# Will this change to a Trainium2 kernel pass its check?

The kernel runs 3 model parts in a row (unet, rnnt, qwen05) on the 8 cores of one Trainium2 chip. It is written with Tile and Bass and kept as a source tree under src/, which a build step joins into one file. The check builds it, runs it in the instruction-level simulator with the race detector on, and compares the outputs with a reference. The source before the change passes.

## The change

~~~diff
--- a/src/common/attend.py
+++ b/src/common/attend.py
@@ -11,7 +11,7 @@
     values: list
     bias: object
     out: object
-def run(k, s, items, p, pt, soft, mask, scores, turns, outs, at, lag, by_act=lambda n: n % 3 != 1, beside=lambda s, step, late: None):
+def run(k, s, items, p, pt, soft, mask, scores, turns, outs, at, lag, by_act=lambda n: n % 3 != 1, fill=None, beside=lambda s, step, late: None):
     nc, banks = k.nc, k.arena.banks
     total = len(items)
     scored, peaks, exps, turned, copied, inverse, mixed, done = ([None] * total for _ in range(8))
@@ -42,6 +42,8 @@
             tiles, w = len(it.values), soft[0:rows, n, :]
             if n >= 2 and turns == outs:
                 s.pe.wait(s.dve, done[n - 2])
+            for _ in range(fill[1] if fill and n == 0 else 0):
+                nc.tensor.matmul(banks(turns[1]), lhsT=k.c.ident[:], rhs=fill[0][:, 0:512], start=True, stop=True)
             s.pe.wait(s.act, exps[n])
             turned[n] = s.pe.up(turn.blocks(k, bank, [p[n % len(p)][0:rows, r * 128 : r * 128 + 128] for r in range(tiles)], rows))
             s.dve.wait(s.act, exps[n])
@@ -55,6 +57,8 @@
             ps, w = banks(outs[n % 2])[0:rows, at : at + 64], soft[0:rows, n, :]
             if n >= 2 and turns != outs:
                 s.pe.wait(s.dve, done[n - 2])
+            for _ in range(fill[2] if fill and n else 0):
+                nc.tensor.matmul(banks(outs[n % 2])[:, 64:512], lhsT=k.c.ident[:], rhs=fill[0][:, 0:448], start=True, stop=True)
             s.pe.wait(*copied[n])
             mixed[n] = s.pe.up(matmul.accumulate(k, ps, ((pt[n % 2][:, r * rows : r * rows + rows], v) for r, v in enumerate(it.values))))
             s.dve.wait(s.pe, mixed[n])
--- a/src/common/stream.py
+++ b/src/common/stream.py
@@ -48,6 +48,9 @@
                     self.queue.dma_start(out=load.out, in_=load.source).then_inc(sem, 16)
                 counts[sem] = counts.get(sem, 0) + 16 * len(group)
                 done[(sem, counts[sem])] = [t[:] for t in {load.tensor.name: load.tensor for load in group}.values()]
+    def pause(self):
+        with self.tc.tile_critical(done={}):
+            self.queue.wait_ge(self.gate, self.opened)
     def beside(self, loads):
         tensors = {load.tensor.name: load.tensor for load in loads}.values()
         with self.tc.tile_critical(done={(self.landed, 16 * len(loads)): [t[:] for t in tensors]}):
--- a/src/qwen05/config.py
+++ b/src/qwen05/config.py
@@ -9,7 +9,8 @@
 HID = 608
 HT = ((0, 128), (128, 128), (256, 128), (384, 128), (512, 96))
 EPS = 1e-6
-FILL = 8
+FILL = 14
+STEP_FILL = (2, 1)
 ROW, MIX, PART, LANES = 0, 1, 2, 4
 OUT = 8
 FIRST = 640
--- a/src/qwen05/fold.py
+++ b/src/qwen05/fold.py
@@ -12,6 +12,8 @@
         for i in range(2):
             for b in range(2):
                 mm = k.nc.tensor.matmul(h.x[b], lhsT=self.p.fold[:, i, :], rhs=h.parts[i][:, cols[b]], start=False, stop=True, skip_group_check=True)
+                if self.last and i == b == 0:
+                    k.stream.open(mm)
         s.pe.up(mm)
         if self.last:
             for b, (line, copy) in enumerate(((s.dve, k.nc.vector.tensor_copy), (s.act, k.nc.scalar.copy))):
--- a/src/qwen05/heads.py
+++ b/src/qwen05/heads.py
@@ -3,7 +3,7 @@
 from src.qwen05 import config as cf
 class Heads(order.Stage):
     def __init__(self, k, p, h, w, norm=None, behind=False):
-        self.k, self.p, self.h, self.layer, self.norm, self.behind = k, p, h, w.layer, norm, behind
+        self.k, self.p, self.h, self.w, self.norm, self.behind = k, p, h, w, norm, behind
     def items(self):
         p, h, out = self.p, self.h, []
         for n in range(4):
@@ -12,12 +12,12 @@
             keys = [(0, cf.HALF * f.g, f.k[rows, :]) for f in p.halves[: h.g]] + [(0, cf.HALF * h.g, h.k[rows, 0:own])]
             values = [p.halves[r // 2].v[:, r % 2, rows] for r in range(t + 1)]
             q = h.q[rows, t % 2 * 128 : t % 2 * 128 + 128]
-            out.append(attend.Item(q=q, keys=keys, shape=(1, 128 * (t + 1)), masked=True, values=values, bias=p.bv[:, self.layer, rows], out=h.mix[t % 2][:, rows]))
+            out.append(attend.Item(q=q, keys=keys, shape=(1, 128 * (t + 1)), masked=True, values=values, bias=p.bv[:, self.w.layer, rows], out=h.mix[t % 2][:, rows]))
         return out
     def uses(self):
         k, p, h = self.k, self.p, self.h
         psum, known = k.arena.over(0, 2, 4, 6), [x for f in p.halves[: h.g + 1] for x in (f.k, f.v)]
-        parts = dict(pe=[h.q, *known, p.mask, k.c.ident, *p.p, *p.pt, *psum], act=[*psum, h.soft, *p.p, *p.pt], dve=[*psum, h.soft, *p.pt, p.bv])
+        parts = dict(pe=[h.q, self.w.v, *known, p.mask, k.c.ident, *p.p, *p.pt, *psum], act=[*psum, h.soft, *p.p, *p.pt], dve=[*psum, h.soft, *p.pt, p.bv])
         for line, tensors in (self.norm.uses() if self.norm else {}).items():
             parts[line] = parts.get(line, []) + tensors
         return parts
@@ -32,8 +32,9 @@
             if (step, late) in steps:
                 norm.step(s, steps[step, late])
         scores = [k.arena.pairs[x][:, b : b + 1, :] for x in (0, 3) for b in range(2)]
+        fill = (self.w.v[:].rearrange("p t c -> p (t c)"), *cf.STEP_FILL)
         by_act = (lambda n: n % 2 == 1) if norm else (lambda n: n > 1)
-        done = attend.run(k, s, self.items(), p.p, p.pt, h.soft, p.mask[:], scores, (4, 5), (2, 0), 0, 3, by_act, beside)
+        done = attend.run(k, s, self.items(), p.p, p.pt, h.soft, p.mask[:], scores, (4, 5), (2, 0), 0, 3, by_act, fill, beside)
         for t in range(2):
             s.finished(s.dve, done[3 - 2 * t], h.mix[t])
     def send(self):
--- a/src/schedule.py
+++ b/src/schedule.py
@@ -60,6 +60,7 @@
         k.store(0, u.slots, range(6))
         qwen_norm.first(k, q, r.yrows, r)
         qwen_layer.run(k, q, w, in_qwen)
+        k.stream.pause()
         for h in q.halves:
             k.store(2, h.slots, h.tiles)
 
~~~

## Review

Nothing has been printed yet beyond the diff. The diff adds filler matmuls inside the run function of src/common/attend.py, writing banks(turns[1]) and banks(outs[n % 2]) columns 64 to 512. Which waits precede those two places, and which instructions read or write the same banks around them?

~~~text
$ cat -n src/common/attend.py | sed -n '1,80p'
1	from typing import NamedTuple
2	from concourse import mybir
3	from src.common import matmul
4	from src.common import turn
5	ALU, ACTF, AX = mybir.AluOpType, mybir.ActivationFunctionType, mybir.AxisListType
6	class Item(NamedTuple):
7	    q: object
8	    keys: list
9	    shape: tuple
10	    masked: bool
11	    values: list
12	    bias: object
13	    out: object
14	def run(k, s, items, p, pt, soft, mask, scores, turns, outs, at, lag, by_act=lambda n: n % 3 != 1, beside=lambda s, step, late: None):
15	    nc, banks = k.nc, k.arena.banks
16	    total = len(items)
17	    scored, peaks, exps, turned, copied, inverse, mixed, done = ([None] * total for _ in range(8))
18	    for step in range(total + lag + 1):
19	        n = step
20	        if n < total:
21	            it, ps, rows = items[n], scores[n % len(scores)], items[n].q.shape[1]
22	            (count, width), w = it.shape, soft[0:rows, n, :]
23	            view = ps[0:rows, 0:count, 0:width]
24	            for x, (b, first, keys) in enumerate(it.keys):
25	                more = it.masked and x == len(it.keys) - 1
26	                mm = nc.tensor.matmul(ps[0:rows, b, first : first + keys.shape[1]], lhsT=it.q, rhs=keys, start=True, stop=not more)
27	            if it.masked:
28	                mm = nc.tensor.matmul(ps[:, 0, width - 128 : width], lhsT=k.c.ident[:], rhs=mask, start=False, stop=True)
29	            scored[n] = s.pe.up(mm)
30	            s.dve.wait(s.pe, scored[n])
31	            peaks[n] = s.dve.up(nc.vector.tensor_reduce(out=w[:, 0:1], in_=view, axis=AX.XY, op=ALU.max, negate=True))
32	            beside(s, step, False)
33	            s.act.wait(s.dve, peaks[n])
34	            if n >= len(p):
35	                s.act.wait(s.pe, turned[n - len(p)])
36	            out = p[n % len(p)][0:rows, 0 : width * count].rearrange("p (b c) -> p b c", c=width)
37	            exps[n] = s.act.up(nc.scalar.activation(out=out, in_=view, func=ACTF.Exp, bias=w[:, 0:1], scale=1.0, accum_out=w[:, 1:2]))
38	        beside(s, step, True)
39	        n = step - lag
40	        if 0 <= n < total:
41	            it, bank, rows = items[n], banks(turns[n % 2]), items[n].q.shape[1]
42	            tiles, w = len(it.values), soft[0:rows, n, :]
43	            if n >= 2 and turns == outs:
44	                s.pe.wait(s.dve, done[n - 2])
45	            s.pe.wait(s.act, exps[n])
46	            turned[n] = s.pe.up(turn.blocks(k, bank, [p[n % len(p)][0:rows, r * 128 : r * 128 + 128] for r in range(tiles)], rows))
47	            s.dve.wait(s.act, exps[n])
48	            inverse[n] = s.dve.up(nc.vector.reciprocal(w[:, 2:3], w[:, 1:2]))
49	            line, copy = (s.act, nc.scalar.copy) if by_act(n) else (s.dve, nc.vector.tensor_copy)
50	            line.wait(s.pe, turned[n])
51	            copied[n] = line, line.up(copy(pt[n % 2][:, 0 : tiles * rows], turn.view(bank, 128, tiles * rows)))
52	        n = step - lag - 1
53	        if n >= 0:
54	            it, rows = items[n], items[n].q.shape[1]
55	            ps, w = banks(outs[n % 2])[0:rows, at : at + 64], soft[0:rows, n, :]
56	            if n >= 2 and turns != outs:
57	                s.pe.wait(s.dve, done[n - 2])
58	            s.pe.wait(*copied[n])
59	            mixed[n] = s.pe.up(matmul.accumulate(k, ps, ((pt[n % 2][:, r * rows : r * rows + rows], v) for r, v in enumerate(it.values))))
60	            s.dve.wait(s.pe, mixed[n])
61	            s.dve.wait(s.dve, inverse[n])
62	            done[n] = s.dve.up(nc.vector.scalar_tensor_tensor(out=it.out, in0=ps, scalar=w[:, 2:3], in1=it.bias, op0=ALU.mult, op1=ALU.add))
63	    return done
~~~

In src/common/attend.py line 57 waits on done[n - 2] for n of 2 or more and line 45 on exps[n]; turn 0 has no done wait because line 43 asks for n of 2 or more, and the later turn blocks have none here because src/qwen05/heads.py passes turns (4, 5) and outs (2, 0). The beside hook at lines 32 and 38 may use the same banks. Following the heads.py hunk: which tiles and norm steps does the hook run alongside the fillers?

~~~text
$ cat -n src/qwen05/heads.py | sed -n '1,60p'
1	from src.common import attend
2	from src.common import order
3	from src.qwen05 import config as cf
4	class Heads(order.Stage):
5	    def __init__(self, k, p, h, w, norm=None, behind=False):
6	        self.k, self.p, self.h, self.layer, self.norm, self.behind = k, p, h, w.layer, norm, behind
7	    def items(self):
8	        p, h, out = self.p, self.h, []
9	        for n in range(4):
10	            j, t = n % 2, h.tiles[1 - n // 2]
11	            rows, own = slice(j * cf.HEAD, (j + 1) * cf.HEAD), 128 * (t % 2 + 1)
12	            keys = [(0, cf.HALF * f.g, f.k[rows, :]) for f in p.halves[: h.g]] + [(0, cf.HALF * h.g, h.k[rows, 0:own])]
13	            values = [p.halves[r // 2].v[:, r % 2, rows] for r in range(t + 1)]
14	            q = h.q[rows, t % 2 * 128 : t % 2 * 128 + 128]
15	            out.append(attend.Item(q=q, keys=keys, shape=(1, 128 * (t + 1)), masked=True, values=values, bias=p.bv[:, self.layer, rows], out=h.mix[t % 2][:, rows]))
16	        return out
17	    def uses(self):
18	        k, p, h = self.k, self.p, self.h
19	        psum, known = k.arena.over(0, 2, 4, 6), [x for f in p.halves[: h.g + 1] for x in (f.k, f.v)]
20	        parts = dict(pe=[h.q, *known, p.mask, k.c.ident, *p.p, *p.pt, *psum], act=[*psum, h.soft, *p.p, *p.pt], dve=[*psum, h.soft, *p.pt, p.bv])
21	        for line, tensors in (self.norm.uses() if self.norm else {}).items():
22	            parts[line] = parts.get(line, []) + tensors
23	        return parts
24	    def emit(self, s):
25	        k, p, h, norm = self.k, self.p, self.h, self.norm
26	        for line, n in h.ready if self.behind else ():
27	            s.pe.wait(line, n)
28	        steps = {(0, False): 1, (1, True): 2} if norm else {}
29	        if norm:
30	            norm.step(s, 0)
31	        def beside(s, step, late):
32	            if (step, late) in steps:
33	                norm.step(s, steps[step, late])
34	        scores = [k.arena.pairs[x][:, b : b + 1, :] for x in (0, 3) for b in range(2)]
35	        by_act = (lambda n: n % 2 == 1) if norm else (lambda n: n > 1)
36	        done = attend.run(k, s, self.items(), p.p, p.pt, h.soft, p.mask[:], scores, (4, 5), (2, 0), 0, 3, by_act, beside)
37	        for t in range(2):
38	            s.finished(s.dve, done[3 - 2 * t], h.mix[t])
39	    def send(self):
40	        k, h = self.k, self.h
41	        if self.norm:
42	            self.norm.send()
43	        k.x.scatter([(h.lane + cf.MIX, h.mixes[16 * t : 16 * t + 16, :, :], h.mix[t][:]) for t in (1, 0)], "R (S s) d -> S s R d")
~~~

In src/qwen05/heads.py lines 28 to 33 the norm runs step 0 before attention, step 1 at (0, False) and step 2 at (1, True); the fillers start with the first turn at attention step 3. The norm comes from the class that src/qwen05/norm.py defines, likely, by its name in the schedule hunk. Which banks and waits do its steps use, and does any access outlast the steps?

~~~text
$ cat -n src/qwen05/norm.py | sed -n '1,80p'
1	from concourse import mybir
2	from src.common import order
3	from src.common import roots
4	from src.common import turn
5	from src.qwen05 import config as cf
6	ALU, ACTF = mybir.AluOpType, mybir.ActivationFunctionType
7	class Norm:
8	    def __init__(self, k, p, h, gain, bank):
9	        self.k, self.p, self.h, self.gain, self.bank = k, p, h, gain, bank
10	    def uses(self):
11	        k, h, psum = self.k, self.h, self.k.arena.over(self.bank)
12	        return dict(pe=[h.h, k.c.ident, *psum], act=[h.bank, h.sq, h.norm, h.h], dve=[h.bank, h.norm, h.h, self.p.cols, *psum], pool=[h.norm, k.c.neg_half])
13	    def step(self, s, step):
14	        v, h, n = self.k.nc.vector, self.h, self.h.norm
15	        if step == 0:
16	            s.act.wait(s.pe, s.pe.n)
17	            s.dve.wait(s.act, s.act.up(self.k.nc.scalar.activation(
18	                out=h.sq[h.span, :], in_=h.both, func=ACTF.Square, scale=cf.C**-0.5, accum_out=n[h.span, 0:1])))
19	            for b in range(2):
20	                s.dve.up(v.tensor_copy(n[h.rows[b], 1:2], n[h.rows[1 - b], 0:1]))
21	            s.dve.own()
22	            s.pool.wait(s.dve, s.dve.up(v.tensor_scalar(
23	                out=n[h.span, 2:3], in0=n[h.span, 0:1], scalar1=n[h.span, 1:2], scalar2=cf.EPS, op0=ALU.add, op1=ALU.add)))
24	            self.rooted = roots.inverse(self.k, s, n[h.span, 3:4], n[h.span, 2:3], h.span.start)
25	        elif step == 1:
26	            s.dve.wait(s.pool, self.rooted)
27	            s.act.wait(s.pool, self.rooted)
28	            scale = [n[rows, 3:4] for rows in h.rows]
29	            self.scaled = [(s.dve, s.dve.up(v.tensor_scalar_mul(h.h[:, 0 : cf.WIDE], h.x[0], scale[0])))]
30	            self.scaled.append((s.act, s.act.up(self.k.nc.scalar.activation(out=h.h[:, cf.WIDE :], in_=h.x[1], func=ACTF.Copy, scale=scale[1]))))
31	        elif step == 2:
32	            for line, count in self.scaled:
33	                s.pe.wait(line, count)
34	            ps = self.k.arena.banks(self.bank)
35	            s.dve.wait(s.pe, s.pe.up(turn.blocks(self.k, ps, [h.h[:, t * 128 : t * 128 + 128] for t in range(cf.KT)], cf.ROWS)))
36	            ps = turn.view(ps, 128, cf.KT * cf.ROWS).rearrange("p (k s) -> p k s", s=cf.ROWS)
37	            gain = self.p.gains[:, self.gain, :].unsqueeze(2).broadcast_to([128, cf.KT, cf.ROWS])
38	            s.finished(s.dve, s.dve.up(v.tensor_tensor(out=h.cols[:], in0=ps, in1=gain, op=ALU.mult)), h.cols)
39	    def send(self):
40	        send(self.k, self.h)
41	def send(k, h, hold=False):
42	    k.x.gather([(h.lane + cf.ROW, h.ht[:].rearrange("p r k s -> p r (k s)"), h.cols[:].rearrange("p k s -> p (k s)"))], "R p f -> S p R f", hold)
43	def first(k, p, rows, work):
44	    nc, v, n, twice = k.nc, k.nc.vector, work.w, slice(0, cf.C - cf.FIRST)
45	    psum = k.arena.over(2)
46	    pe = [rows, work.scaled, k.c.ident, *psum, *k.arena.over(cf.X)]
47	    with order.section(k, act=[rows, work.sq, n], pe=pe, dve=[rows, work.sq, work.scaled, n, p.cols, *psum], pool=[n, k.c.neg_half]) as s:
48	        s.act.up(nc.scalar.activation(out=work.sq[:, twice.stop :], in_=rows[:, twice.stop :], func=ACTF.Square, scale=cf.C**-0.5, accum_out=n[:, 0:1]))
49	        s.dve.up(v.scalar_tensor_tensor(out=work.sq[:, twice], in0=rows[:, twice], scalar=2.0 / cf.C, in1=rows[:, twice], op0=ALU.mult, op1=ALU.mult, accum_out=n[:, 1:2]))
50	        s.dve.wait(s.act, s.act.n)
51	        s.dve.own()
52	        s.pool.wait(s.dve, s.dve.up(v.tensor_scalar(out=n[:, 2:3], in0=n[:, 0:1], scalar1=n[:, 1:2], scalar2=cf.EPS, op0=ALU.add, op1=ALU.add)))
53	        for h in p.halves:
54	            mine = k.c.ident[0:64, 32 * h.g : 32 * h.g + 32]
55	            for b, at, part in ((0, 0, slice(0, cf.WIDE)), (1, 0, slice(cf.WIDE, cf.FIRST)), (1, cf.FIRST - cf.WIDE, twice)):
56	                out = h.x[b][:, at : at + part.stop - part.start]
57	                s.pe.up(nc.tensor.matmul(out, lhsT=mine, rhs=rows[:, part], start=at == 0, stop=True, skip_group_check=True))
58	        s.dve.wait(s.pool, roots.inverse(k, s, n[:, 3:4], n[:, 2:3]))
59	        s.pe.wait(s.dve, s.dve.up(v.tensor_scalar_mul(work.scaled[:], rows[:], n[:, 3:4])))
60	        s.dve.wait(s.pe, s.pe.up(turn.blocks(k, k.arena.banks(2), [work.scaled[:, t * 128 : t * 128 + 128] for t in range(cf.FIRST // 128)], 64)))
61	        ps = turn.view(k.arena.banks(2), 128, cf.FIRST // 2).rearrange("p (k s) -> p k s", s=64)
62	        for h in p.halves:
63	            for lo, hi in ((0, 5), (5, 7)):
64	                gain = p.gains[:, 0, lo:hi].unsqueeze(2).broadcast_to([128, hi - lo, cf.ROWS])
65	                done = s.dve.up(v.tensor_tensor(out=h.cols[:, lo:hi, :], in0=ps[:, 0 : hi - lo, 32 * h.g : 32 * h.g + 32], in1=gain, op=ALU.mult))
66	            s.finished(s.dve, done, h.cols)
67	    for h in p.halves:
68	        send(k, h, hold=h.g == 1)
69	    k.x.gather([(cf.OUT, p.out1[t][:], rows[16 * t : 16 * t + 16, :]) for t in range(4)], "R s c -> S (R s) c")
~~~

src/qwen05/norm.py lines 31 to 38 put transposes into banks(self.bank), and DVE reads them at attention step 1; exps[0] alone would not order a step 3 filler after that read, so the bank number decides. Following Norm, Heads and the FILL constant of the diff: which bank is passed, in what order do the stages run, and where is FILL used?

~~~text
$ grep -rnE 'Norm\(|Heads\(|Fold\(|FILL|\.open\(|arena\.over\(|\.stream\b|attend\.run|cf\.X\b|order\.run' src
src/qwen05/down.py:23:                    k.stream.open(mm)
src/qwen05/norm.py:11:        k, h, psum = self.k, self.h, self.k.arena.over(self.bank)
src/qwen05/norm.py:45:    psum = k.arena.over(2)
src/qwen05/norm.py:46:    pe = [rows, work.scaled, k.c.ident, *psum, *k.arena.over(cf.X)]
src/qwen05/config.py:12:FILL = 8
src/qwen05/layer.py:16:            joined(k, Project(k, p, a, w), Heads(k, p, a, w, behind=True))
src/qwen05/layer.py:21:            joined(k, Fold(k, p, b), Heads(k, p, a, w, Norm(k, p, b, 2, BANK)))
src/qwen05/layer.py:24:        joined(k, Mixed(k, a, w), Heads(k, p, b, w, Norm(k, p, a, 2 * i + 1, BANK)))
src/qwen05/layer.py:28:        joined(k, Mixed(k, b, w), Up(k, p, a, w, LAST, Norm(k, p, b, 2 * i + 1, BANK)), Down(k, a, w))
src/qwen05/layer.py:31:        joined(k, Fold(k, p, a, last=i == 1), Up(k, p, b, w, LAST, None if i else Norm(k, p, a, 2, BANK)), Table(k, "Exp"), Down(k, b, w))
src/qwen05/layer.py:32:    joined(k, Fold(k, p, b, last=True))
src/qwen05/tables.py:23:    v, psum = k.nc.vector, k.arena.over(7)
src/qwen05/tables.py:29:    nc, v, psum = k.nc, k.nc.vector, k.arena.over(5, 6)
src/qwen05/project.py:17:        pe = [w.q, w.k, w.v, h.ht, h.vt, p.perm, k.c.ident, *h.raw, *k.arena.over(2, 4, 6)]
src/qwen05/project.py:18:        return dict(pe=pe, act=[*h.raw, p.cols, h.vt, h.v, *k.arena.over(2, 6)], dve=[*k.arena.over(4), *rope])
src/qwen05/project.py:28:                    k.stream.open(mm)
src/qwen05/plan.py:15:        [self.bank], at = k.arena.over(cf.X), 2 * cf.ROWS * g
src/qwen05/plan.py:17:        self.both, self.x = k.arena.banks(cf.X)[self.span, 0 : cf.WIDE], [k.arena.banks(cf.X)[x, 0 : cf.WIDE] for x in self.rows]
src/qwen05/mixed.py:9:        k, h, psum = self.k, self.h, self.k.arena.over(BANK)
src/qwen05/fold.py:3:class Fold(order.Stage):
src/qwen05/load.py:2:from src.common.stream import Load, whole
src/qwen05/heads.py:4:class Heads(order.Stage):
src/qwen05/heads.py:19:        psum, known = k.arena.over(0, 2, 4, 6), [x for f in p.halves[: h.g + 1] for x in (f.k, f.v)]
src/qwen05/heads.py:36:        done = attend.run(k, s, self.items(), p.p, p.pt, h.soft, p.mask[:], scores, (4, 5), (2, 0), 0, 3, by_act, beside)
src/schedule.py:19:    send = k.stream.send
src/schedule.py:34:            fill.run(k, k.arena.pairs[2], r.w_in, qwen_config.FILL)
src/schedule.py:48:    with tc.manual_schedule(), k.x.open(u.shared + q.shared):
src/schedule.py:50:        k.stream.beside(unet_load.third(k, u))
src/schedule.py:52:        unet_layer.run(k, u, in_unet, lambda: (rnnt_layer.ahead(k, r), [r.w_back, r.state0, *k.arena.over(4)]))
src/common/matmul.py:6:            k.stream.open(last)
src/common/kernel.py:13:        self.stream, self.pid = stream.Stream(self), self.nc.sync.partition_id()
src/rnnt/first.py:8:    v, psum, banks = k.nc.vector, k.arena.over(BANK), k.arena.banks
src/rnnt/first.py:22:    with order.section(k, pe=[p.seed, p.state0, p.w_back, k.c.ident, *k.arena.over(*cf.BANKS)]) as s:
src/rnnt/first.py:23:        k.stream.open(lstm.seed(k, p))
src/rnnt/config.py:12:FILL = 8
src/rnnt/lstm.py:44:    nc, v, a, psum = k.nc, k.nc.vector, k.nc.scalar, k.arena.over(*cf.BANKS)
src/rnnt/lstm.py:61:                                opened.append(k.stream.open(last))
src/rnnt/layer.py:22:        fill.emit(k, k.arena.banks(6), p.w_in, cf.FILL)
src/rnnt/up.py:7:    psum = k.arena.over(2, 4, 6)
src/rnnt/load.py:1:from src.common.stream import Load, whole
(50 lines in all)
~~~

The grep showed Norm built with the name BANK in src/qwen05/layer.py and stream.open in src/qwen05/down.py line 23, src/qwen05/project.py line 28 and src/common/matmul.py line 6; the value of BANK and the remaining order are unread, and the FILL use is at src/schedule.py line 34. Following those layer.py lines: what is BANK, in what order do the stages run, and when are weights w sent or replaced?

~~~text
$ cat -n src/qwen05/layer.py | sed -n '1,60p'
1	from src.common.order import Table, joined
2	from src.qwen05.down import Down
3	from src.qwen05.fold import Fold
4	from src.qwen05.heads import Heads
5	from src.qwen05.mixed import Mixed
6	from src.qwen05.norm import Norm
7	from src.qwen05.project import Project
8	from src.qwen05.up import Up
9	FIRST, LAST = slice(0, 3), slice(3, 5)
10	BANK = 2
11	def run(k, p, weights, during):
12	    a, b = p.halves
13	    during(0, "start")
14	    for i, w in enumerate(weights):
15	        if i == 0:
16	            joined(k, Project(k, p, a, w), Heads(k, p, a, w, behind=True))
17	            during(i, "project a")
18	        else:
19	            joined(k, Project(k, p, a, w))
20	            during(i, "project a")
21	            joined(k, Fold(k, p, b), Heads(k, p, a, w, Norm(k, p, b, 2, BANK)))
22	        joined(k, Project(k, p, b, w))
23	        during(i, "project b")
24	        joined(k, Mixed(k, a, w), Heads(k, p, b, w, Norm(k, p, a, 2 * i + 1, BANK)))
25	        k.table("Silu")
26	        joined(k, Up(k, p, a, w, FIRST))
27	        during(i, "up a")
28	        joined(k, Mixed(k, b, w), Up(k, p, a, w, LAST, Norm(k, p, b, 2 * i + 1, BANK)), Down(k, a, w))
29	        joined(k, Up(k, p, b, w, FIRST))
30	        during(i, "up b")
31	        joined(k, Fold(k, p, a, last=i == 1), Up(k, p, b, w, LAST, None if i else Norm(k, p, a, 2, BANK)), Table(k, "Exp"), Down(k, b, w))
32	    joined(k, Fold(k, p, b, last=True))
~~~

The src/common/stream.py hunk adds pause, which waits on self.gate for self.opened, and fold.py now calls open on the first matmul of each Fold built with last=True. Following that hunk: how does open count, who increments and waits on gate, and would the added increment leave any other wait reachable early or blocked?

~~~text
$ cat -n src/common/stream.py | sed -n '1,75p'
1	from typing import NamedTuple
2	from src.common.arena import BYTES
3	RING = 3
4	PIECE = 340_000
5	class Load(NamedTuple):
6	    tensor: object
7	    out: object
8	    source: object
9	def whole(tensor, source):
10	    return Load(tensor, tensor[:], source)
11	def size(load):
12	    n = BYTES[load.tensor.dtype]
13	    for x in load.out.shape:
14	        n *= x
15	    return n
16	def pieces(load):
17	    n, count = load.out.shape[1], -(-size(load) // PIECE)
18	    step = -(-n // count)
19	    return [Load(load.tensor, load.out[:, x : min(x + step, n)], load.source[:, x : min(x + step, n)]) for x in range(0, n, step)]
20	class Stream:
21	    def __init__(self, k):
22	        self.tc, self.queue = k.tc, k.nc.sync
23	        self.ring = [k.tc.alloc_semaphore(f"load{i}") for i in range(RING)]
24	        self.gate, self.opened, self.turn = k.tc.alloc_semaphore("gate"), 0, 0
25	        self.other, self.landed = k.nc.scalar, k.tc.alloc_semaphore("load_act")
26	    def open(self, inst):
27	        inst.then_inc(self.gate, 1)
28	        self.opened += 1
29	        return self.opened
30	    def send(self, groups, gates=()):
31	        gates, parts = [*gates] + [self.opened] * (len(groups) - len(gates)), []
32	        for gate, group in zip(gates, groups):
33	            if sum(size(load) for load in group) <= PIECE:
34	                parts.append((gate, group))
35	            else:
36	                parts += [(gate, [piece]) for load in group for piece in pieces(load)]
37	        done, counts, passed = {}, {}, 0
38	        with self.tc.tile_critical(done=done):
39	            for gate, group in parts:
40	                if gate > passed:
41	                    self.queue.wait_ge(self.gate, gate)
42	                    passed = gate
43	                sem = self.ring[self.turn % RING]
44	                self.turn += 1
45	                if counts.get(sem):
46	                    self.queue.wait_ge(sem, counts[sem])
47	                for load in group:
48	                    self.queue.dma_start(out=load.out, in_=load.source).then_inc(sem, 16)
49	                counts[sem] = counts.get(sem, 0) + 16 * len(group)
50	                done[(sem, counts[sem])] = [t[:] for t in {load.tensor.name: load.tensor for load in group}.values()]
51	    def beside(self, loads):
52	        tensors = {load.tensor.name: load.tensor for load in loads}.values()
53	        with self.tc.tile_critical(done={(self.landed, 16 * len(loads)): [t[:] for t in tensors]}):
54	            for load in loads:
55	                self.other.dma_start(out=load.out, in_=load.source).then_inc(self.landed, 16)
~~~

BANK is 2 in src/qwen05/layer.py line 10, and stream.py lines 26 to 29 add one to gate per open while only send waits on it. Line 57 of attend.py and the DVE copy of turn 0 come before later bank 2 writes. Heads of half b runs after during(i, "project b"), so w.v may be replaced there. What does in_qwen send at that point in src/schedule.py, and what surrounds pause?

~~~text
$ cat -n src/schedule.py | sed -n '1,75p'
1	from src.common import fill
2	from src.common.kernel import Kernel
3	from src.qwen05 import config as qwen_config
4	from src.qwen05 import layer as qwen_layer
5	from src.qwen05 import load as qwen_load
6	from src.qwen05 import norm as qwen_norm
7	from src.qwen05 import plan as qwen_plan
8	from src.qwen05 import tables as qwen_tables
9	from src.rnnt import layer as rnnt_layer
10	from src.rnnt import load as rnnt_load
11	from src.rnnt import plan as rnnt_plan
12	from src.unet import layer as unet_layer
13	from src.unet import load as unet_load
14	from src.unet import plan as unet_plan
15	def run(tc, ins, outs):
16	    k = Kernel(tc, ins, outs)
17	    u, r, q = unet_plan.Plan(k), rnnt_plan.Plan(k), qwen_plan.Plan(k)
18	    w = [qwen_plan.Weights(k, i) for i in range(2)]
19	    send = k.stream.send
20	    def in_unet(stage):
21	        if stage == "conv1":
22	            send(unet_load.second(k, u) + rnnt_load.w_in(k, r, 0, 3) + qwen_load.mixed(k, w[0], 0, 0))
23	            qwen_tables.fixed(k, q)
24	        elif stage == "norm2":
25	            qwen_tables.vectors(k, q)
26	            qwen_tables.angles(k, q)
27	            rnnt_layer.prepare(k, r)
28	        elif stage == "conv2":
29	            send(rnnt_load.w_in(k, r, 3, 5) + qwen_load.mixed(k, w[0], 0, 1))
30	        elif stage == "heads":
31	            send(unet_load.fourth(k, u) + rnnt_load.second(k, r) + rnnt_load.third(k, r))
32	    def in_qwen(i, stage):
33	        if stage == "start":
34	            fill.run(k, k.arena.pairs[2], r.w_in, qwen_config.FILL)
35	        elif i == 0 and stage == "project a":
36	            send(qwen_load.up(k, w[0], 0)[:1])
37	        elif i == 0 and stage == "project b":
38	            send(qwen_load.up(k, w[0], 0)[1:] + qwen_load.down(k, w[0], 0))
39	        elif i == 0 and stage == "up a":
40	            k.rows(1, q.out1)
41	            send(qwen_load.projections(k, w[1], 1) + qwen_load.mixed(k, w[1], 1, 0) + qwen_load.mixed(k, w[1], 1, 1))
42	        elif i == 0 and stage == "up b":
43	            send(qwen_load.up(k, w[1], 1)[:1])
44	        elif i == 1 and stage == "project a":
45	            send(qwen_load.up(k, w[1], 1)[1:])
46	        elif i == 1 and stage == "project b":
47	            send(qwen_load.down(k, w[1], 1))
48	    with tc.manual_schedule(), k.x.open(u.shared + q.shared):
49	        send(unet_load.first(k, u) + qwen_load.vectors(k, q) + rnnt_load.first(k, r))
50	        k.stream.beside(unet_load.third(k, u))
51	        k.table("Silu")
52	        unet_layer.run(k, u, in_unet, lambda: (rnnt_layer.ahead(k, r), [r.w_back, r.state0, *k.arena.over(4)]))
53	        k.table("Sigmoid")
54	        gates = rnnt_layer.steps(k, r, u.y, u.yrows, u.yout)
55	        unet_layer.send(k, u)
56	        send(rnnt_load.fourth(k, r) + qwen_load.projections(k, w[0], 0), [*gates, gates[-1]])
57	        k.table("Exp")
58	        rnnt_layer.mlp(k, r)
59	        k.x.arrive(hold=True)
60	        k.store(0, u.slots, range(6))
61	        qwen_norm.first(k, q, r.yrows, r)
62	        qwen_layer.run(k, q, w, in_qwen)
63	        for h in q.halves:
64	            k.store(2, h.slots, h.tiles)
~~~

At project b, src/schedule.py lines 37 and 38 send the rest of the up weights and the down weights of layer 0, and lines 46 and 47 the down weights of layer 1, before Heads of half b reads w.v in the changed kernel. The pause follows the last fold and precedes the final stores. src/qwen05/plan.py was printed in the grep as holding cf.X and is imported for Weights here. Where are w.v and the up and down tiles placed, do their bytes overlap, and how large is w.v?

~~~text
$ cat -n src/qwen05/plan.py | sed -n '1,80p'
1	from src.common.arena import BF16, F32
2	from src.qwen05 import config as cf
3	class Weights:
4	    def __init__(self, k, i):
5	        put = k.arena.region(f"qwen weights {i}")
6	        self.layer = i
7	        self.q, self.k, self.v = (put(f"q{i}_w{n}", [128, 7, 128], BF16) for n in "qkv")
8	        self.o = put(f"q{i}_wo", [128, 7, cf.C], BF16)
9	        self.gate, self.up = put(f"q{i}_wg", [128, 7, cf.HID], BF16), put(f"q{i}_wu", [128, 7, cf.HID], BF16)
10	        self.down = put(f"q{i}_wd", [128, 5, cf.C], BF16)
11	class Half:
12	    def __init__(self, k, put, first, shared, slots, g):
13	        self.g, self.tiles, self.lane = g, (2 * g, 2 * g + 1), cf.LANES * g
14	        name = lambda n: f"q{'ab'[g]}_{n}"
15	        [self.bank], at = k.arena.over(cf.X), 2 * cf.ROWS * g
16	        self.span, self.rows = slice(at, at + 2 * cf.ROWS), [slice(at + cf.ROWS * b, at + cf.ROWS * (b + 1)) for b in range(2)]
17	        self.both, self.x = k.arena.banks(cf.X)[self.span, 0 : cf.WIDE], [k.arena.banks(cf.X)[x, 0 : cf.WIDE] for x in self.rows]
18	        self.h, self.cols = put(name("h"), [cf.ROWS, cf.C], BF16), put(name("cols"), [128, cf.KT, cf.ROWS], BF16)
19	        self.sq, self.norm = put(name("sq"), [128, cf.WIDE], BF16), put(name("norm"), [128, 4], F32)
20	        self.ht = first(name("ht"), [128, 8, cf.KT, cf.ROWS], BF16)
21	        self.raw = [put(name(f"raw{i}"), [128, cf.HALF], BF16) for i in range(2)]
22	        self.t1 = [put(name(f"t1{i}"), [128, cf.HALF], BF16) for i in range(2)]
23	        self.t2 = [put(name(f"t2{i}"), [128, cf.HALF], BF16) for i in range(2)]
24	        self.q, self.k = put(name("q"), [128, cf.HALF], BF16), put(name("k"), [128, cf.HALF], BF16)
25	        self.vt, self.v = put(name("vt"), [128, cf.HALF], BF16), put(name("v"), [128, 2, 128], BF16)
26	        self.soft = put(name("soft"), [128, 4, 4], F32)
27	        self.mix = [put(name(f"mix{t}"), [128, 128], BF16) for t in range(2)]
28	        self.mixes, self.mixt = shared(name("mixes"), [cf.ROWS, 8, 128], BF16), put(name("mixt"), [128, 7, cf.ROWS], BF16)
29	        self.hid = put(name("hid"), [128, 5, cf.HALF], BF16)
30	        self.part = [put(name(f"part{t}"), [128, cf.C], BF16) for t in range(2)]
31	        self.parts = [shared(name(f"parts{t}"), [128, cf.C], BF16) for t in range(2)]
32	        self.slots = slots(name("slots"), [cf.ROWS, 8, cf.C], BF16)
33	        self.shared = [self.ht, self.mixes, *self.parts, self.slots]
34	class Plan:
35	    def __init__(self, k):
36	        put = k.arena.region("tables")
37	        self.mask, self.perm = put("q_mask", [128, 128], BF16), put("q_perm", [128, 128], BF16)
38	        self.same, self.fold = put("q_same", [128, 16], F32), put("q_fold", [128, 2, cf.ROWS], BF16)
39	        self.cos, self.sin = put("q_cos", [128, cf.T], BF16), put("q_sin", [128, cf.T], BF16)
40	        self.bv = put("q_bv", [128, 2, 128], BF16)
41	        self.rows, self.cols = put("q_rows", [4 + 4 * cf.KT, 128], BF16), put("q_cols", [128, 4 + 4 * cf.KT], F32)
42	        self.gains = self.cols[:, 4:].rearrange("p (n t) -> p n t", t=cf.KT)
43	        put = k.arena.region("angles")
44	        self.angles = [put(f"q_angle{i}", [128, 4, 32], BF16) for i in range(2)]
45	        self.angles4 = [put(f"q_angle4{i}", [128, 4, 4, 32], BF16) for i in range(2)]
46	        places = [k.arena.region(f"qwen half {g}") for g in range(2)]
47	        put = places[1]
48	        self.p = [put(f"q_p{i}", [128, 512], BF16) for i in range(4)]
49	        self.pt = [put(f"q_pt{i}", [128, 512], BF16) for i in range(2)]
50	        self.sg = [put(f"q_sg{i}", [128, cf.HALF], F32) for i in range(2)]
51	        others = [k.arena.region(f"qwen {name}") for name in ("first", "shared", "slots")]
52	        out = k.arena.region("rnnt out")
53	        self.halves = [Half(k, place, *others, g) for g, place in enumerate(places)]
54	        self.out1 = [out(f"q_out1{t}", [128, cf.FIRST], BF16) for t in range(4)]
55	        self.shared = [*self.out1, *(t for h in self.halves for t in h.shared)]
~~~

src/qwen05/plan.py puts q, k, v, o, gate, up and down of one layer in one region with w.v of 7 times 128 BF16 columns, so 512 columns exist; those lines did not show the region offsets. Following the region call there: where is each region placed, does put advance within a region, and what lies on the bytes of qwen weights 0 and 1?

~~~text
$ grep -rnE . src/common/arena.py
1:from concourse import mybir
2:F32, BF16 = mybir.dt.float32, mybir.dt.bfloat16
3:BYTES = {F32: 4, BF16: 2}
4:BANK = 512
5:KB = 1024
6:SIZE = 207 * KB + 512
7:REGIONS = {
8:    "consts": (0, 1.75),
9:    "tables": (1.75, 12.5),
10:    "unet weights": (12.5, 27.5),
11:    "rnnt rows": (12.5, 15.25),
12:    "qwen first": (15.25, 22.5),
13:    "rnnt weights": (27.5, 109),
14:    "unet gathers": (54, 62),
15:    "unet convs": (62, 68.5),
16:    "qwen weights 1": (27.5, 70.5),
17:    "qwen half 0": (70.75, 97.75),
18:    "qwen shared": (97.75, 109),
19:    "qwen half 1": (109, 141.5),
20:    "unet work": (109, 145.5),
21:    "rnnt work": (109, 141.5),
22:    "rnnt vectors": (145.5, 151.5),
23:    "rnnt state": (165.5, 166.25),
24:    "rnnt out": (22.5, 27.5),
25:    "unet slots": (151.75, 161.75),
26:    "qwen weights 0": (162, 205),
27:    "zeros": (162, 164),
28:    "unet more": (164, 165.5),
29:    "angles": (205, 207.5),
30:    "unet out": (205, 206.25),
31:    "qwen slots": (162, 190),
32:}
33:class Arena:
34:    def __init__(self, tc):
35:        self.nc = tc.nc
36:        self.slab = self.nc.alloc_sbuf_tensor("arena", [128, SIZE], mybir.dt.uint8)
37:        self.base = self.nc.sbuf_base - SIZE
38:        sizes = {0: 2, 2: 1, 3: 1, 4: 2, 6: 2}
39:        self.psum = {n: self.nc.alloc_psum_tensor(f"banks{n}", [128, count, BANK], F32) for n, count in sizes.items()}
40:        self.pairs = {n // 2: self.psum[n] for n in (0, 4, 6)}
(56 lines in all)
~~~

The arena lookup is the other half of the memory question; heads.py adds w.v to the pe list of uses, which the joined sections read. Following that list and the joined calls in src/qwen05/layer.py: how does src/common/order.py, imported there, turn uses into tile accesses and what orders the stages of one section?

~~~text
$ cat -n src/common/order.py | sed -n '1,80p'
1	from contextlib import contextmanager
2	class Line:
3	    def __init__(self, tc, engine, name):
4	        self.engine, self.sem, self.n = engine, tc.alloc_semaphore(name), 0
5	    def up(self, inst):
6	        inst.then_inc(self.sem, 1)
7	        self.n += 1
8	        return self.n
9	    def wait(self, other, n):
10	        if n > 0:
11	            self.engine.wait_ge(other.sem, n)
12	    def own(self):
13	        self.wait(self, self.n)
14	class Lines:
15	    def __init__(self, tc):
16	        nc = tc.nc
17	        self.pe, self.act, self.dve = Line(tc, nc.tensor, "pe"), Line(tc, nc.scalar, "act"), Line(tc, nc.vector, "dve")
18	        self.pool = Line(tc, nc.gpsimd, "pool")
19	        self.early = []
20	    def finished(self, line, n, *tensors):
21	        self.early.append((line, n, tensors))
22	@contextmanager
23	def section(k, **uses):
24	    done, lines = {}, k.lines
25	    lines.early = []
26	    for name in uses:
27	        getattr(lines, name).n = 0
28	    with k.tc.tile_critical(done=done):
29	        yield lines
30	        for line, n, tensors in [(getattr(lines, e), getattr(lines, e).n, t) for e, t in uses.items()] + lines.early:
31	            done.setdefault((line.sem, n), []).extend(t[:] for t in tensors)
32	def joined(k, *stages):
33	    uses = {}
34	    for stage in stages:
35	        for line, tensors in stage.uses().items():
36	            uses[line] = uses.get(line, []) + tensors
37	    with section(k, **uses) as s:
38	        for stage in stages:
39	            stage.emit(s)
40	    for stage in stages:
41	        stage.send()
42	class Stage:
43	    def __init__(self, k):
44	        self.k = k
45	    def uses(self):
46	        return {}
47	    def send(self):
48	        pass
49	class Table(Stage):
50	    def __init__(self, k, func):
51	        self.k, self.func = k, func
52	    def emit(self, s):
53	        self.k.table(self.func)
~~~

src/common/arena.py lines 13 to 31 place qwen weights 0 at 162 to 205 KB and 1 at 27.5 to 70.5 KB, with slots over the former and rnnt weights over the latter; order.py line 30 keeps w.v in the section's PE uses. Following FILL in the diff, src/schedule.py line 34 and the new parameter order: what do fill loops index, and who else calls attend.run?

~~~text
$ grep -rnE 'attend\.run\(|w_in.*put\(|def emit\(k|def run\(k, (psum|bank|banks|ps|pair|out|to|into)|for (n|i|_|x|t) in range\(\w+\):|start=True, stop=True\)|section\(k, pe=\[' src
src/qwen05/down.py:14:        for i in range(2):
src/qwen05/down.py:30:        for i in range(2):
src/qwen05/tables.py:20:        for i in range(2):
src/qwen05/tables.py:24:    with order.section(k, pe=[p.rows, k.c.ident, *psum], dve=[p.cols, *psum]) as s:
src/qwen05/tables.py:31:    with order.section(k, pe=[k.c.ident, *p.angles4, *psum], dve=dve) as s:
src/qwen05/tables.py:37:            for i in range(4):
src/qwen05/project.py:32:            s.dve.wait(s.pe, s.pe.up(nc.tensor.matmul(swapped[:, j, 0 : cf.HALF], lhsT=p.perm[:], rhs=h.raw[j][:], start=True, stop=True)))
src/qwen05/fold.py:12:        for i in range(2):
src/qwen05/load.py:25:    for i in range(2):
src/qwen05/heads.py:9:        for n in range(4):
src/qwen05/heads.py:36:        done = attend.run(k, s, self.items(), p.p, p.pt, h.soft, p.mask[:], scores, (4, 5), (2, 0), 0, 3, by_act, beside)
src/qwen05/heads.py:37:        for t in range(2):
src/common/fill.py:3:def emit(k, bank, w, count):
src/common/fill.py:7:    for _ in range(count):
src/common/fill.py:8:        mm = k.nc.tensor.matmul(bank, lhsT=ident[:], rhs=cols[:, 0:512], start=True, stop=True)
src/common/fill.py:10:def run(k, pair, w, count):
src/common/fill.py:11:    with order.section(k, pe=[w, k.c.ident32 if w.dtype == F32 else k.c.ident, pair]) as s:
src/common/groupnorm.py:19:    dve.wait(s.pe, s.pe.up(nc.tensor.matmul(ps[0:80, 0:1], lhsT=k.c.centers[:], rhs=mean, start=True, stop=True)))
src/common/groupnorm.py:22:    done = s.pe.up(nc.tensor.matmul(ps[0:80, 1:2], lhsT=k.c.groups[:], rhs=var, start=True, stop=True))
src/rnnt/down.py:6:def emit(k, s, p, hid):
src/rnnt/first.py:9:    with order.section(k, pe=[p.rows, *p.hc, k.c.ident, *psum], dve=[p.cols, p.seed, p.state0, p.cell, *psum]) as s:
src/rnnt/first.py:22:    with order.section(k, pe=[p.seed, p.state0, p.w_back, k.c.ident, *k.arena.over(*cf.BANKS)]) as s:
src/rnnt/lstm.py:47:    with order.section(k, pe=[p.w_in, x, p.w_back, p.trail, *psum], act=[*work, *psum], dve=dve) as s:
src/rnnt/project.py:9:def emit(k, s, p):
src/rnnt/plan.py:7:        self.w_in, self.w_back = put("r_win", [128, 5, 2560], BF16), put("r_wback", [128, 5, 2560], BF16)
src/rnnt/up.py:9:def emit(k, s, p):
src/unet/project.py:17:def emit(k, s, p):
src/unet/conv.py:4:    with order.section(k, pe=[w, *h, pair]) as s:
src/unet/enter.py:5:    with order.section(k, pe=[p.xs, k.c.ident, pair]) as s:
src/unet/heads.py:26:        counts = attend.run(k, s, items(p), p.p, p.pt, p.soft, None, [k.arena.pairs[n] for n in (0, 3, 2)], (2, 3), (2, 3), 448, 2, beside=beside)
src/unet/heads.py:27:        for t in range(6):
src/unet/norms.py:22:    return order.section(k, pe=[*small, *turned], dve=[*small, *source], pool=[p.w, k.c.neg_half], act=[p.w, *source])
~~~

src/common/fill.py line 8 reads columns 0 to 512 whatever the count, and src/unet/heads.py line 26 passes beside by keyword, so both questions close. The bank 5 filler precedes the wait at attend.py line 45, so in the joined Project and Heads of layer.py line 16 h.ready must guard it. Following the bank pairs listed in src/qwen05/project.py lines 17 and 18: what does h.ready contain, and who reads bank 5 and bank 2?

~~~text
$ cat -n src/qwen05/project.py | sed -n '1,70p'
1	from concourse import mybir
2	from src.common import matmul
3	from src.common import order
4	from src.common.arena import BF16
5	from src.qwen05 import config as cf
6	ACTF = mybir.ActivationFunctionType
7	def by_core(t):
8	    return t.rearrange("p (r i s) -> p r i s", r=8, i=2)
9	def by_token(t):
10	    return t.rearrange("p (i r s) -> p r i s", i=2, r=8)
11	class Project(order.Stage):
12	    def __init__(self, k, p, h, w):
13	        self.k, self.p, self.h, self.w = k, p, h, w
14	    def uses(self):
15	        k, p, h, w = self.k, self.p, self.h, self.w
16	        rope = [*h.raw, *h.t1, *h.t2, h.q, h.k, p.cos, p.sin]
17	        pe = [w.q, w.k, w.v, h.ht, h.vt, p.perm, k.c.ident, *h.raw, *k.arena.over(2, 4, 6)]
18	        return dict(pe=pe, act=[*h.raw, p.cols, h.vt, h.v, *k.arena.over(2, 6)], dve=[*k.arena.over(4), *rope])
19	    def emit(self, s):
20	        k, p, h, w = self.k, self.p, self.h, self.w
21	        nc, v, pairs, at = k.nc, k.nc.vector, k.arena.pairs, slice(h.g * cf.HALF, (h.g + 1) * cf.HALF)
22	        qk, swapped, vt = pairs[3], pairs[2], k.arena.banks(2)
23	        turned = vt.bitcast(BF16)[:, 2 * cf.HALF : 3 * cf.HALF]
24	        def product(out, wt, tiles=range(cf.KT), gate=False):
25	            for t in tiles:
26	                mm = nc.tensor.matmul(out, lhsT=wt[:, t, :], rhs=h.ht[:, :, t, :], start=t == 0, stop=t == cf.KT - 1)
27	                if gate and t == 0:
28	                    k.stream.open(mm)
29	            return mm
30	        def swap(j):
31	            s.pe.wait(s.act, raw[j])
32	            s.dve.wait(s.pe, s.pe.up(nc.tensor.matmul(swapped[:, j, 0 : cf.HALF], lhsT=p.perm[:], rhs=h.raw[j][:], start=True, stop=True)))
33	            s.dve.wait(s.dve, s.dve.up(v.tensor_mul(h.t2[j][:], swapped[:, j, 0 : cf.HALF], p.sin[:, at])))
34	            s.dve.up(v.tensor_add(by_token((h.k if j else h.q)[:]), by_core(h.t1[j][:]), by_core(h.t2[j][:])))
35	        raw = []
36	        for j, wt in enumerate((w.q, w.k)):
37	            ps = qk[:, j, 0 : cf.HALF]
38	            s.act.wait(s.pe, s.pe.up(product(ps, wt, gate=j == 0)))
39	            bias = p.cols[:, 2 * w.layer + j : 2 * w.layer + j + 1]
40	            raw.append(s.act.up(nc.scalar.activation(out=h.raw[j][:], in_=ps, func=ACTF.Identity, scale=1.0 if j else 0.125, bias=bias)))
41	            s.dve.wait(s.act, raw[j])
42	            s.dve.up(v.tensor_mul(h.t1[j][:], h.raw[j][:], p.cos[:, at]))
43	            if j == 0:
44	                continue
45	            swap(0)
46	            product(vt[:, 0 : cf.HALF], w.v, range(4))
47	            swap(1)
48	        s.act.wait(s.pe, s.pe.up(product(vt[:, 0 : cf.HALF], w.v, range(4, cf.KT))))
49	        s.pe.wait(s.act, s.act.up(nc.scalar.copy(by_token(h.vt[:]), by_core(vt[:, 0 : cf.HALF]))))
50	        for r in range(2):
51	            mm = nc.tensor.transpose(turned[:, r * 128 : r * 128 + 128], h.vt[:, r * 128 : r * 128 + 128], k.c.ident[:])
52	        s.act.wait(s.pe, s.pe.up(mm))
53	        h.ready = [(s.dve, s.dve.n), (s.act, s.act.up(nc.scalar.copy(h.v[:].rearrange("p r c -> p (r c)"), turned)))]
~~~

src/qwen05/project.py line 53 shows h.ready holding the final DVE count and the last ACT copy, so PE waits at heads.py line 27 for the bank 5 reads at line 33 and the bank 2 reads at lines 49 and 53. The filler hazards close on read lines; the Tile handling of pause with an empty done and the rest of the sync queue stay unread. Does the changed kernel pass the check?

## Verdict

1. The change adds PE filler matmuls in attention, raises FILL, opens the gate in the last folds and adds pause.
2. Bank 5, n=0: the filler precedes the exps[0] wait of attend.py line 45. In the joined Project and Heads, heads.py line 27 waits on h.ready, whose DVE count (project.py line 53) covers the swapped reads of line 33. Norm uses bank 2 (layer.py line 10).
3. Bank 0, n=1: its readers of scores[0] end by exps[0], awaited at line 45 before the first turn; n=3 also waits done[1].
4. Bank 2: the filler skips n=0, so Norm's DVE read (norm.py line 38) is safe. At n=2, done[0] is awaited, and it is later on DVE. Columns 64 to 512 miss the output at 0 to 64.
5. w.v: 7 times 128 columns cover 512. Project has read it already, its region is the layer's own, up and down are separate tiles of it, and heads.py adds it to the PE uses.
6. FILL sets how often one matmul is repeated, with the same operands and the same output bank (fill.py lines 7 and 8). unet/heads.py line 26 passes beside by keyword.
7. Gate: the fold increments the first matmul, while s.pe.up takes the last. Pause awaits the full count after all of the layer's emission, and no Stream.send follows the last folds.
8. Open: the lib handling of an empty done and other sync-queue users were not read; a block there weighs most but is likely absent, since send waits on gate likewise.

Forecast: passes.

## The check

~~~text
tile_stack_unet_rnnt_qwen05.py: 47 modules, 1544 lines
Relative error of output 0 in the simulator: 2.671e-03
Relative error of output 1 in the simulator: 3.643e-03
Relative error of output 2 in the simulator: 4.241e-03
1 passed
~~~

## What the pass rests on

The changed kernel passed with all three outputs close to the reference. The choice that skips turn 0 in the second filler loop keeps bank 2 free while DVE reads the transposes at src/qwen05/norm.py line 38, so it is the candidate. Following turn.view there: which columns and element type does the view of the bank span, and do they reach column 64?

~~~text
$ grep -rnE . src/common/turn.py
1:from src.common.arena import BF16
2:def blocks(k, bank, sources, width):
3:    ps = bank.bitcast(BF16)
4:    for i, src in enumerate(sources):
5:        p, q = src.shape
6:        last = k.nc.tensor.transpose(ps[0:q, i * width : i * width + p], src, k.c.ident[0:p, 0:p])
7:    return last
8:def view(bank, rows, cols):
9:    return bank.bitcast(BF16)[0:rows, 0:cols]
~~~

The filler would touch columns 64 to 512, so the width of the norm view tells whether the two overlap in bytes. Following cf.KT and cf.ROWS at src/qwen05/norm.py lines 35 and 36, with the filler counts of the diff: what values do the constants have, and does the product of tiles and rows pass the filler's first column?

~~~text
$ grep -rnE . src/qwen05/config.py
1:T = 512
2:C = 896
3:KT = 7
4:HALF = 256
5:ROWS = 32
6:WIDE = 448
7:HEAD = 64
8:HEADS = 7
9:HID = 608
10:HT = ((0, 128), (128, 128), (256, 128), (384, 128), (512, 96))
11:EPS = 1e-6
12:FILL = 14
13:STEP_FILL = (2, 1)
14:ROW, MIX, PART, LANES = 0, 1, 2, 4
15:OUT = 8
16:FIRST = 640
17:X = 3
18:MASKED = -(2.0**100)
~~~

A missing order may show as a report of the race detector. Following the name RaceCondition for a data race in the check: where in the libraries is it described, and does it judge by semaphore order or by the simulated times?

~~~text
$ grep -rnE 'RaceCondition|race_detect|race detect|happens.before|vector clock' lib/concourse
(library or docs, not printed)
~~~

KT 7 times ROWS 32 gives 224 BF16 columns in turn.view, that is 112 F32 columns, beyond the filler's first column 64; the library grep pointed to lib/concourse/race_detector.pyi lines 41 to 54 and did not show the rule. Following those lines: does the detector judge by semaphore order, and what does its PSUM bank conflict class cover?

~~~text
$ cat -n lib/concourse/race_detector.pyi | sed -n '1,80p'
(library or docs, not printed)
~~~

race_detector.pyi names an engine's clock (SenderClock) and gives PsumBankConflict two cases: unordered accesses of two engines to one bank in the same 32-partition quadrant, where reads count and shared bytes are not needed, and writes to it by matmuls of different row tiles. Time alone would likely not excuse the access. The test is the skipped turn 0 of the second filler loop. Without it, does a race appear on bank 2 between the PE filler and the DVE read at src/qwen05/norm.py line 38?

The condition that n is nonzero keeps the second filler out of bank 2 at turn 0. Norm puts its transposes in bank 2 and DVE reads 224 BF16 columns, or 112 F32 columns, at norm.py line 38. PE is first ordered after that read by the wait on copied[0], a DVE copy, which stands after the filler. By then PE has waited for exps[0] and exps[1], whose DVE peaks precede the read. A filler at turn 0 therefore overwrites columns 64 to 112 without order.

~~~diff
--- a/src/common/attend.py
+++ b/src/common/attend.py
@@ -57,7 +57,7 @@
             ps, w = banks(outs[n % 2])[0:rows, at : at + 64], soft[0:rows, n, :]
             if n >= 2 and turns != outs:
                 s.pe.wait(s.dve, done[n - 2])
-            for _ in range(fill[2] if fill and n else 0):
+            for _ in range(fill[2] if fill else 0):
                 nc.tensor.matmul(banks(outs[n % 2])[:, 64:512], lhsT=k.c.ident[:], rhs=fill[0][:, 0:448], start=True, stop=True)
             s.pe.wait(*copied[n])
             mixed[n] = s.pe.up(matmul.accumulate(k, ps, ((pt[n % 2][:, r * rows : r * rows + rows], v) for r, v in enumerate(it.values))))
~~~

Data race: the race detector stops the run with a RaceCondition or PsumBankConflict on bank 2, between the PE filler matmul in attend.py and the DVE tensor_tensor of norm.py line 38.

~~~text
tile_stack_unet_rnnt_qwen05.py: 47 modules, 1544 lines
E   concourse.bass_interp.WorkerRaceCondition: Worker process crashed during simulation: 2 (exit code 1), 3 (exit code 1), 4 (exit code 1), 5 (exit code 1), 6 (exit code 1), 7 (exit code 1), 8 (exit code 1)
E   Worker 2 raised bass_rust.PsumBankConflict: PSUM bank conflict (core 1): PE WRITE(banks2) and the earlier DVE READ(banks2) both use PSUM bank 2, partitions 0-31, and nothing orders them: the earlier instruction is DVE instruction #192 and engine PE is only synchronized with DVE instructions through #191. Two engines may not access one 2048-byte PSUM bank within the same 32-partition quadrant at the same time, reads included and whether or not their bytes overlap (here partitions 0-127 on DVE and 0-127 on PE): the bank is one single-ported RAM per partition and the hardware does not arbitrate. On trn2 the NEFF runs to completion and NRT reports TRAINIUM_NC_ERROR_TYPE_PSUM_COLLISION (NRT_EXEC_COMPLETED_WITH_ERR, code 1004), a colliding read can return corrupted data and a colliding Activation or DVE write is mostly dropped; measured for every pairing of a PE write, an Activation read or write and a DVE read or write in one block, clean across quadrants and across banks. Order the two with a semaphore wait, or put them on different banks. (neuron-cc's scheduler fences such pairs, in
E   Prior Instruction I-2448 : DVE TensorTensor wait:S[collective_0_88]>=112 out=[dt.bfloat16@timed_kernel/qa_cols_225_set:[[224, 128], [1, 224]]] in=[dt.bfloat16@banks2_set:[[1024, 128], [1, 224]], dt.float32@timed_kernel/q_cols_211_set+11:[[32, 128], [1, 7], [0, 32]]] op=AluOpType.mult  update:S[dve]++1 layer=timed_kernel
E   Current Instruction I-2483 :  PE Matmult out=[dt.float32@banks2_set+64:[[512, 128], [1, 448]]] in=[dt.bfloat16@timed_kernel/q0_wv_282_set:[[896, 128], [1, 448]], dt.bfloat16@timed_kernel/ident_95_set:[[128, 128], [1, 128]]] start_tensor_calc=True stop_tensor_calc=True tile_size=(128, 128) tile_position=(0, 0)  layer=timed_kernel
E   Prior READ AP: PhysicalAccessPattern(ap=[[1024, 128], [1, 224]], offset=0, dtype=dt.bfloat16, dynamic_ap_info=None, memref='banks2', memsetref='banks2_set', shape_register=None, bass_ap=None)
E   Current WRITE AP: PhysicalAccessPattern(ap=[[512, 128], [1, 448]], offset=64, dtype=dt.float32, dynamic_ap_info=None, memref='banks2', memsetref='banks2_set', shape_register=None, bass_ap=None)
E   Prior Instruction Traceback:
E     File "test_sim_stack_unet_rnnt_qwen05.py", line 1161, in test_tile_stack_unet_rnnt_qwen05
E       _rtest()
E     File "test_sim_stack_unet_rnnt_qwen05.py", line 867, in test_tile_stack_unet_rnnt_qwen05
E       _ret = tile_stack_unet_rnnt_qwen05_kernel(tc, ins, outs)
E     File "src/main.py:6, in tile_stack_unet_rnnt_qwen05_kernel
E       schedule__run(tc, ins, outs)
E     File "src/schedule.py:62, in schedule__run
E       qwen05_layer__run(k, q, w, in_qwen)
E     File "src/qwen05/layer.py:24, in qwen05_layer__run
E       common_order__joined(k, qwen05_mixed__Mixed(k, a, w), qwen05_heads__Heads(k, p, b, w, qwen05_norm__Norm(k, p, a, 2 * i + 1, qwen05_layer__BANK)))
E     File "src/common/order.py:39, in common_order__joined
E       stage.emit(s)
E     File "src/qwen05/heads.py:37, in emit
E       done = common_attend__run(k, s, self.items(), p.p, p.pt, h.soft, p.mask[:], scores, (4, 5), (2, 0), 0, 3, by_act, fill, beside)
E     File "src/common/attend.py:38, in common_attend__run
E       beside(s, step, True)
E     File "src/qwen05/heads.py:33, in beside
E       norm.step(s, steps[step, late])
E     File "src/qwen05/norm.py:38, in step
E       s.finished(s.dve, s.dve.up(v.tensor_tensor(out=h.cols[:], in0=ps, in1=gain, op=qwen05_norm__ALU.mult)), h.cols)
E   Current Instruction Traceback:
E     File "test_sim_stack_unet_rnnt_qwen05.py", line 1161, in test_tile_stack_unet_rnnt_qwen05
E       _rtest()
E     File "test_sim_stack_unet_rnnt_qwen05.py", line 867, in test_tile_stack_unet_rnnt_qwen05
E       _ret = tile_stack_unet_rnnt_qwen05_kernel(tc, ins, outs)
E     File "src/main.py:6, in tile_stack_unet_rnnt_qwen05_kernel
E       schedule__run(tc, ins, outs)
E     File "src/schedule.py:62, in schedule__run
E       qwen05_layer__run(k, q, w, in_qwen)
E     File "src/qwen05/layer.py:24, in qwen05_layer__run
E       common_order__joined(k, qwen05_mixed__Mixed(k, a, w), qwen05_heads__Heads(k, p, b, w, qwen05_norm__Norm(k, p, a, 2 * i + 1, qwen05_layer__BANK)))
E     File "src/common/order.py:39, in common_order__joined
E       stage.emit(s)
...
E       done = common_attend__run(k, s, self.items(), p.p, p.pt, h.soft, p.mask[:], scores, (4, 5), (2, 0), 0, 3, by_act, fill, beside)
E     File "src/common/attend.py:61, in common_attend__run
E       nc.tensor.matmul(banks(outs[n % 2])[:, 64:512], lhsT=k.c.ident[:], rhs=fill[0][:, 0:448], start=True, stop=True)
E   (The other workers' errors are in this exception's `raised`, and on stderr.)
1 failed
~~~

## Why

The changed kernel passed. In src/common/attend.py, the second filler loop skips turn 0. In an attention call with a Norm, PE's first write to bank 2 after Norm's transposes is therefore the mix matmul, which follows the wait on copied[0]. There copied[0] is a DVE copy issued after DVE's read of bank 2 at src/qwen05/norm.py line 38, so that wait covers the read. Removing only the skip gave a PsumBankConflict: the filler's write to bank 2 met that TensorTensor read, DVE instruction #192, with PE synchronized only through #191. The runs do not isolate the fillers on banks 5 and 0, the larger FILL, the extra gate increments or pause.

To carry away: in these runs, PE's turn 0 write to the bank that Norm's DVE read uses held behind the wait on copied[0], and failed ahead of it.

Read before the verdict: src/common/attend.py:1-80, src/qwen05/heads.py:1-60, src/qwen05/norm.py:1-80, src/qwen05/layer.py:1-60, src/common/stream.py:1-75, src/schedule.py:1-75, src/qwen05/plan.py:1-80, src/common/order.py:1-80, src/qwen05/project.py:1-70.
